# Will this change to a Trainium2 kernel pass its check?

The kernel runs 3 model parts in a row (ditxl, bertb, codegen350) on the 8 cores of one Trainium2 chip. It is written with Tile and Bass and kept as a source tree under src/, which a build step joins into one file. The check builds it, runs it in the instruction-level simulator with the race detector on, and compares the outputs with a reference. The source before the change passes.

## The change

~~~diff
--- a/src/bertb/attn.py
+++ b/src/bertb/attn.py
@@ -34,7 +34,7 @@
     return c.a.bank(3 + half)[0:MY_T, 0 : 6 * (E + 1)].rearrange("p (h e) -> p h e", h=6)
 def mix_pe(c, half):
     if half == 0:
-        c.pe.wait_ge(c.s.bv_in, 48)
+        c.pe.wait_ge(c.s.bv_in, 16)
     c.pe.wait_ge(c.s.bt_ev, 3 * half + 3)
     for s in range(3):
         for i in range(6):
--- a/src/bertb/layer.py
+++ b/src/bertb/layer.py
@@ -2,10 +2,12 @@
 from src.bertb import attn, loads, mlp, proj, qkv
 from src.codegen350 import loads as codegen, prep
 from src.ditxl import mlp as ditxl
-SENDS = 16
+SENDS = 18
 PE = "S0 S1 S2 S3 T0 S4 T1 S5 T2 X0 T3 T4 T5 X1"
 DVE = "S0 S1 S2 T0 S3 T1 S4 T2 S5 T3 X0 T4 T5 X1"
 def run(c):
+    loads.vectors(c)
+    qkv.values_sp(c)
     loads.late(c)
     codegen.run(c)
     qkv.pool(c)
@@ -23,7 +25,6 @@
     prep.keys_pe(c, range(0, 6))
     mlp.columns_pe(c)
     prep.keys_pe(c, range(6, 12))
-    qkv.values(c)
     for m in range(6):
         attn.exp_act(c, m)
     mlp.up_act(c)
--- a/src/bertb/loads.py
+++ b/src/bertb/loads.py
@@ -10,16 +10,16 @@
 def early(c):
     w = {n: c.x[f"bertb_w_{n}"][:, :].rearrange("(k p) c -> p k c", p=128) for n in ("q", "k", "v", "o", "up")}
     c.sp.wait_ge(c.s.q_pe, 10)
+    c.sp.wait_ge(c.s.m_pe, 3)
+    c.sp.wait_ge(c.s.rx_h2c, PER_SEND)
     for i, n in enumerate("qkv"):
         issue(c, AT[n], c.a["bw_qkv"][:, i, :, :], w[n])
     issue(c, AT["o"], c.a["bw_o"][:], w["o"])
-    c.sp.wait_ge(c.s.m_pe, 3)
-    c.sp.wait_ge(c.s.rx_h2, PER_SEND)
     issue(c, AT["up"], c.a["bw_up"][:], w["up"])
-def late(c):
+def vectors(c):
     for n in VECTORS:
         issue(c, AT[n], c.a[n][:], c.x[f"bertb_{KEYS[n]}"][:].partition_broadcast(MY_T))
+def late(c):
     c.sp.wait_ge(c.s.rx_k, PER_SEND)
-    c.sp.wait_ge(c.s.rx_v, PER_SEND)
     issue(c, AT["down"], c.a["bw_down"][:], c.x["bertb_w_down"][:, :].rearrange("(k p) c -> p k c", p=128))
 
--- a/src/bertb/plan.py
+++ b/src/bertb/plan.py
@@ -13,7 +13,7 @@
     ]],
     "act": [[
         ("dy_stays", (128, 1152), BF),
-        ("bxT", (128, KT * MY_T), BF), ("bqT", (128, KT, 64), BF), ("bkT", (128, KT * MY_T), BF), ("bv", (MY_T, D), BF),
+        ("bxT", (128, KT * MY_T), BF), ("bqT", (128, KT, 64), BF), ("bkT", (128, KT * MY_T), BF), ("bv", (MY_T, HEADS, E + 1), BF),
         ("bnmax", (128, 6), F32), ("brinv", (MY_T, HEADS), F32), ("bmixT", (128, KT * MY_T), BF),
         ("bx1", (MY_T, D), F32), ("bt", (MY_T, D), F32), ("bxn", (MY_T, D), BF), ("bx1T", (128, KT * MY_T), BF), ("bhidT", (128, HM * MY_T), BF),
         ("bst", (MY_T, 24), F32), ("bmv", (MY_T, 2), F32), ("brstd", (MY_T, 1), F32),
--- a/src/bertb/qkv.py
+++ b/src/bertb/qkv.py
@@ -3,7 +3,7 @@
 from src.common.arena import BF
 from src.common.blocks import by_tiles, transposes
 from src.common.stream import landed
-from src.bertb.config import CHUNK, COL_K, COL_Q, D, HEADS, KT, MY_T, SCALE
+from src.bertb.config import CHUNK, COL_K, COL_Q, D, E, HEADS, KT, MY_T, SCALE
 from src.bertb.loads import AT
 ALU = mybir.AluOpType
 def columns(c, first, n):
@@ -11,7 +11,7 @@
 def tiles(ap):
     return ap.rearrange("p (m t) -> p m t", t=MY_T)
 def v_all(c):
-    return c.a.dram("bv_dram", (8 * MY_T, D), BF)
+    return c.a.dram("bv_dram", (8 * MY_T, HEADS * (E + 1)), BF)
 def pe(c):
     a, s, pe = c.a, c.s, c.pe
     pe.wait_ge(s.f_dve, 2)
@@ -42,26 +42,27 @@
     for n in (0, 1):
         v.wait_ge(s.bq_pe, 3 + n)
         at = slice(CHUNK * n, CHUNK * n + CHUNK)
-        v.tensor_tensor(a["bv"][:, at], a.bank(3 + n)[0:MY_T, 0:CHUNK], a["bbv"][:, at], ALU.add).then_inc(s.bq_dve, 1)
+        ps, bias = (t.rearrange("p (h e) -> p h e", e=E) for t in (a.bank(3 + n)[0:MY_T, 0:CHUNK], a["bbv"][:, at]))
+        v.tensor_tensor(a["bv"][:, 6 * n : 6 * n + 6, 0:E], ps, bias, ALU.add).then_inc(s.bq_dve, 1)
     v.wait_ge(s.bq_pe, 5)
     v.wait_ge(s.b_pool, 1)
     v.scalar_tensor_tensor(a["bqT"][:, :, 0:MY_T], tiles(a.bank(2)[:, 0 : KT * MY_T]), SCALE, columns(c, COL_Q, KT), op0=ALU.mult, op1=ALU.add).then_inc(s.bq_dve, 1)
 def pool(c):
     a, s, g = c.a, c.s, c.pool
     g.memset(a["bqT"][:], 0.0)
-    g.memset(a["bv_all"][:, :, :, 64:65], 1.0).then_inc(s.b_pool, 1)
+    g.memset(a["bv"][:, :, E : E + 1], 1.0).then_inc(s.b_pool, 1)
     g.wait_ge(s.bq_dve, 2)
     exchange.gather(c, a["bkT_all"][:], a["bkT"][:], s.rx_k)
     g.wait_ge(s.bq_dve, 4)
-    exchange.send(c, v_all(c)[:, :], a["bv"][:], s.rx_v, repeat="R p f -> S (R p) f")
+    g.wait_ge(s.b_pool, 1)
+    exchange.send(c, v_all(c)[:, :], a["bv"][:].rearrange("p h e -> p (h e)"), s.rx_v, repeat="R p f -> S (R p) f")
+    g.wait_ge(s.rx_k, exchange.PER_SEND)
+    g.wait_ge(s.rx_v, exchange.PER_SEND)
 def residual(c):
     a, g, s = c.a, c.pool, c.s
     g.wait_ge(*landed(c, AT["bbo"]))
     g.tensor_tensor(a["bx1"][:], a["dy"][0:MY_T, 0:D], a["bbo"][:], ALU.add).then_inc(s.b_pool, 1)
-def values(c):
-    c.act.wait_ge(c.s.rx_v, exchange.PER_SEND)
-    c.act.wait_ge(c.s.b_pool, 1)
-    for s in range(3):
-        src = v_all(c)[128 * s : 128 * s + 128, :].rearrange("p (h e) -> p h e", h=HEADS)
-        c.act.dma_start(out=c.a["bv_all"][:, s, :, 0:64], in_=src).then_inc(c.s.bv_in, 16)
+def values_sp(c):
+    c.sp.wait_ge(c.s.rx_v, exchange.PER_SEND)
+    c.sp.dma_start(out=c.a["bv_all"][:], in_=v_all(c)[:, :].rearrange("(s p) (h e) -> p s h e", p=128, h=HEADS)).then_inc(c.s.bv_in, 16)
 
--- a/src/codegen350/layer.py
+++ b/src/codegen350/layer.py
@@ -1,5 +1,5 @@
 from src.codegen350 import attn, mlp, prep, qkv
-SENDS = 18
+SENDS = 20
 def run(c):
     qkv.pool(c)
     mlp.pool(c)
--- a/src/ditxl/layer.py
+++ b/src/ditxl/layer.py
@@ -2,7 +2,7 @@
 from src.common.order import steps
 from src.bertb import loads as bertb
 from src.ditxl import attn, gates, ln1, loads, mlp, mod, proj, qkv
-SENDS = 11
+SENDS = 13
 ATTN_PE = "Q0 Q1 S0 S1 Q2 T0 S2 Q3 T1 S3 V0 V1 T2 S4 V2 V3 T3 S5 V4 V5 T4 S6 T5 S7 M X0 T6 S8 T7 S9 T8 S10 T9 S11 T10 T11 X1"
 ATTN_ACT = "Q0 E0 Q2 E1 E2 V0 V1 E3 V2 V3 E4 V4 V5 E5 E6 E7 E8 E9 E10 E11"
 ATTN_DVE = "Q1 S0 S1 T0 S2 Q3 T1 S3 T2 S4 T3 S5 T4 S6 T5 S7 M X0 T6 S8 T7 S9 T8 S10 N T9 S11 T10 T11 X1"
@@ -27,9 +27,9 @@
     gates.pool(c)
     attn.mix_send(c, 1)
     proj.pool_residual(c)
+    mlp.pad(c)
     proj.pool_rstd(c)
     proj.send(c)
-    mlp.pad(c)
     mlp.residual(c)
     mlp.down_send(c)
     c.pool.wait_ge(c.s.tx, SENDS * c.pool.remote_dma_broadcast_local_sem_inc)
--- a/src/ditxl/mlp.py
+++ b/src/ditxl/mlp.py
@@ -9,21 +9,30 @@
     return slice(CHUNK * n, CHUNK * n + CHUNK)
 def up_pe(c):
     h2 = c.a["dh2_all"][:].rearrange("p r (k t) -> p r k t", k=KT)
+    def product(n, k):
+        m, half = divmod(n, 2)
+        w = c.a["dw_up"][:, k, 128 * m : 128 * m + HT[m]]
+        return c.pe.matmul(c.a.bank(n % 8)[0 : HT[m], 0:CHUNK], w, h2[:, 4 * half : 4 * half + 4, k, :], start=k == 0, stop=k == KT - 1)
     c.pe.wait_ge(*landed(c, AT["w_up"]))
-    c.pe.wait_ge(c.s.rx_h2, exchange.PER_SEND)
+    c.pe.wait_ge(c.s.p_dve, 7)
+    c.pe.wait_ge(c.s.p_act, 2)
+    for piece, rx in enumerate((c.s.rx_h2a, c.s.rx_h2b, c.s.rx_h2c)):
+        c.pe.wait_ge(rx, exchange.PER_SEND)
+        if piece < 2:
+            for k in range(3 * piece, 3 * piece + 3):
+                for n in range(8):
+                    product(n, k)
     for n in range(10):
-        m, half = divmod(n, 2)
-        if n >= 4:
-            c.pe.wait_ge(c.s.u_act, n - 3)
-        for k in range(KT):
-            w = c.a["dw_up"][:, k, 128 * m : 128 * m + HT[m]]
-            last = c.pe.matmul(c.a.bank(n % 4)[0 : HT[m], 0:CHUNK], w, h2[:, 4 * half : 4 * half + 4, k, :], start=k == 0, stop=k == KT - 1)
+        if n >= 8:
+            c.pe.wait_ge(c.s.u_act, n - 7)
+        for k in range(6 if n < 8 else 0, KT):
+            last = product(n, k)
         last.then_inc(c.s.u_pe, 1)
 def up_act(c):
     for n in range(10):
         m, half = divmod(n, 2)
         c.act.wait_ge(c.s.u_pe, n + 1)
-        ps = c.a.bank(n % 4)[0 : HT[m], 0:CHUNK].rearrange("p (r c t) -> p r c t", r=4, c=6)
+        ps = c.a.bank(n % 8)[0 : HT[m], 0:CHUNK].rearrange("p (r c t) -> p r c t", r=4, c=6)
         out = c.a["dhidT"][0 : HT[m], m, :].rearrange("p (c r t) -> p r c t", c=6, r=8)[:, 4 * half : 4 * half + 4]
         bias = c.a["cols"][0 : HT[m], COL_UP + m : COL_UP + m + 1]
         c.act.activation(out, ps, AF.Gelu_apprx_tanh, bias=bias).then_inc(c.s.u_act, 1)
--- a/src/ditxl/proj.py
+++ b/src/ditxl/proj.py
@@ -6,6 +6,7 @@
 from src.ditxl.loads import AT
 ALU, AF = mybir.AluOpType, mybir.ActivationFunctionType
 HALVES = (range(0, 5), range(5, KT))
+PIECES = (6, 7, 4)
 def at(n):
     return slice(CHUNK * n, CHUNK * n + CHUNK)
 def tile(k):
@@ -28,12 +29,25 @@
             last = c.pe.matmul(a.bank(1 + n)[0:MY_T, 0:CHUNK], a["dmixT"][:, tile(k)], a["dw_o"][:, k, at(n)], start=k == 0, stop=k == KT - 1)
         last.then_inc(s.p_pe, 1)
     c.pe.wait_ge(s.g_act, 6)
-    for i, ks in enumerate(HALVES):
-        for k in ks:
-            if k % 3 == 0:
-                c.pe.wait_ge(s.p_dve, 3 + k // 3)
-            last = transposes(c.nc, turned(c, 6 + i, ks)[:, tile(k - ks[0])], [a["dxn2"][:, 128 * k : 128 * k + 128]], a["perm"])
+    for n in range(3):
+        c.pe.wait_ge(s.p_dve, 3 + n)
+        ins = [a["dxn2"][:, 128 * k : 128 * k + 128] for k in range(3 * n, 3 * n + 3)]
+        for i, t in enumerate(ins):
+            last = transposes(c.nc, piece_bank(c, n)[:, tile(i)], [t], a["perm"])
         last.then_inc(s.p_pe, 1)
+def piece_bank(c, n):
+    return c.a.bank16(PIECES[n])[:, 0 : 3 * MY_T]
+def piece_out(c, n):
+    a = c.a
+    (c.act if n == 1 else c.dve).wait_ge(c.s.p_pe, 6 + n)
+    for i in range(3):
+        k = 3 * n + i
+        gain, bias = a["dmod"][:, 36 + k : 37 + k], a["dmod"][:, 27 + k : 28 + k]
+        if n == 1:
+            last = c.act.activation(a["dh2T"][:, tile(k)], piece_bank(c, n)[:, tile(i)], AF.Identity, bias=bias, scale=gain)
+        else:
+            last = c.dve.tensor_scalar(a["dh2T"][:, tile(k)], piece_bank(c, n)[:, tile(i)], gain, bias, op0=ALU.mult, op1=ALU.add)
+    last.then_inc(c.s.p_act if n == 1 else c.s.p_dve, 1)
 def pool_residual(c):
     c.pool.wait_ge(c.s.g_act, 3)
     for n in ("bo", "own1", "own0"):
@@ -62,22 +76,16 @@
     v.wait_ge(s.p_pool, 2)
     for n in range(3):
         norms.shift_scale(c.nc, a["dxn2"][:, at(n)], a["dx1"][:, at(n)], mv[:, 0:1], a["drstd"][0:MY_T, 0:1]).then_inc(s.p_dve, 1)
-    v.wait_ge(s.p_pe, 6)
-    for k in HALVES[0]:
-        gain, bias = a["dmod"][:, 36 + k : 37 + k], a["dmod"][:, 27 + k : 28 + k]
-        last = v.tensor_scalar(a["dh2T"][:, tile(k)], turned(c, 6, HALVES[0])[:, tile(k)], gain, bias, op0=ALU.mult, op1=ALU.add)
-    last.then_inc(s.p_dve, 1)
+    piece_out(c, 0)
+    piece_out(c, 2)
 def act(c):
     a, s = c.a, c.s
     c.act.wait_ge(s.p_pe, 2)
     c.act.copy(a["dmixT"][:, 5 * MY_T :], turned(c, 5, HALVES[1])).then_inc(s.p_act, 1)
-    c.act.wait_ge(s.p_pe, 7)
-    for k in HALVES[1]:
-        gain, bias = a["dmod"][:, 36 + k : 37 + k], a["dmod"][:, 27 + k : 28 + k]
-        last = c.act.activation(a["dh2T"][:, tile(k)], turned(c, 7, HALVES[1])[:, tile(k - 5)], AF.Identity, bias=bias, scale=gain)
-    last.then_inc(s.p_act, 1)
+    piece_out(c, 1)
 def send(c):
-    c.pool.wait_ge(c.s.p_dve, 6)
-    c.pool.wait_ge(c.s.p_act, 2)
-    exchange.gather(c, c.a["dh2_all"][:], c.a["dh2T"][:], c.s.rx_h2)
+    for n, (sem, count, rx) in enumerate(((c.s.p_dve, 6, c.s.rx_h2a), (c.s.p_act, 2, c.s.rx_h2b), (c.s.p_dve, 7, c.s.rx_h2c))):
+        c.pool.wait_ge(sem, count)
+        at = slice(3 * MY_T * n, 3 * MY_T * n + 3 * MY_T)
+        exchange.gather(c, c.a["dh2_all"][:, :, at], c.a["dh2T"][:, at], rx)
 
~~~

## Review

The change puts the new values_sp before loads.late at the head of bertb's run, splits rx_h2 into rx_h2a, rx_h2b and rx_h2c, and moves bv_all to one SP load. Which lines of src set, wait on or place rx_h2, rx_k, rx_v, bv_in, b_pool, bv_all and the vector loads?

~~~text
$ grep -rnE 'rx_h2|rx_k|rx_v|bv_in|b_pool|bv_all|bv_dram|"bv"|loads\.|bertb\.(early|late)|SENDS|PER_SEND|turned|SLOT' src
src/ditxl/proj.py:13:def turned(c, bank, ks):
src/ditxl/proj.py:18:    c.pe.wait_ge(s.rx_mix, 2 * exchange.PER_SEND)
src/ditxl/proj.py:21:        transposes(c.nc, turned(c, 4 + i, ks), [mix[:, 128 * k : 128 * k + 128] for k in ks], a["id_b"]).then_inc(s.p_pe, 1)
src/ditxl/proj.py:35:            last = transposes(c.nc, turned(c, 6 + i, ks)[:, tile(k - ks[0])], [a["dxn2"][:, 128 * k : 128 * k + 128]], a["perm"])
src/ditxl/proj.py:50:    v.tensor_copy(a["dmixT"][:, 0 : 5 * MY_T], turned(c, 4, HALVES[0])).then_inc(s.p_dve, 1)
src/ditxl/proj.py:68:        last = v.tensor_scalar(a["dh2T"][:, tile(k)], turned(c, 6, HALVES[0])[:, tile(k)], gain, bias, op0=ALU.mult, op1=ALU.add)
src/ditxl/proj.py:73:    c.act.copy(a["dmixT"][:, 5 * MY_T :], turned(c, 5, HALVES[1])).then_inc(s.p_act, 1)
src/ditxl/proj.py:77:        last = c.act.activation(a["dh2T"][:, tile(k)], turned(c, 7, HALVES[1])[:, tile(k - 5)], AF.Identity, bias=bias, scale=gain)
src/ditxl/proj.py:82:    exchange.gather(c, c.a["dh2_all"][:], c.a["dh2T"][:], c.s.rx_h2)
src/ditxl/layer.py:5:SENDS = 11
src/ditxl/layer.py:10:    loads.first(c)
src/ditxl/layer.py:11:    bertb.early(c)
src/ditxl/layer.py:35:    c.pool.wait_ge(c.s.tx, SENDS * c.pool.remote_dma_broadcast_local_sem_inc)
src/ditxl/mlp.py:13:    c.pe.wait_ge(c.s.rx_h2, exchange.PER_SEND)
src/ditxl/mlp.py:75:    c.pe.wait_ge(c.s.rx_rs, 6 * exchange.PER_SEND)
src/ditxl/mod.py:59:    v.wait_ge(rx, exchange.PER_SEND)
src/ditxl/loads.py:5:NAMES = ["x3", "cond", "cond16", "mod", "mod16", "x4", *ROWS, "x5", "x0", "x1", "x2", "wq", "wk", "wv", "mod_b", "mod16_b", "bv"]
src/ditxl/loads.py:42:    load("bv", a["dbv"][:], x["ditxl_b_v"][:].partition_broadcast(128))
src/ditxl/qkv.py:50:    c.pool.wait_ge(*landed(c, AT["bv"]))
src/schedule.py:7:from src.common.exchange import PER_SEND
src/schedule.py:17:    with section(c, "bertb", late=[(c.s.rx_y, PER_SEND, "dy_all"), (c.s.rx_y1, PER_SEND, "by_all")]):
src/common/exchange.py:1:PER_SEND = 16
src/bertb/proj.py:44:    v.wait_ge(s.b_pool, 2)
src/bertb/proj.py:46:    v.wait_ge(s.b_pool, 3)
src/bertb/proj.py:57:    norms.rstd(c, a["brstd"][:], a["bmv"][:, 1:2], EPS).then_inc(s.b_pool, 1)
src/bertb/proj.py:67:    last.then_inc(s.b_pool, 1)
src/bertb/layer.py:5:SENDS = 16
src/bertb/layer.py:9:    loads.late(c)
src/bertb/layer.py:17:    c.pool.wait_ge(c.s.tx, SENDS * c.pool.remote_dma_broadcast_local_sem_inc)
src/bertb/mlp.py:40:    v.wait_ge(s.b_pool, 4)
src/bertb/mlp.py:46:    v.wait_ge(s.b_pool, 5)
src/bertb/mlp.py:51:    v.wait_ge(s.b_pool, 6)
src/bertb/mlp.py:58:    norms.rstd(c, a["brstd"][:], a["bmv"][:, 1:2], EPS).then_inc(s.b_pool, 1)
src/bertb/mlp.py:60:    norms.rstd(c, a["brstd"][:], a["bmv"][:, 1:2], EPS).then_inc(s.b_pool, 1)
src/bertb/attn.py:10:        c.pe.wait_ge(c.s.rx_k, exchange.PER_SEND)
src/bertb/attn.py:37:        c.pe.wait_ge(c.s.bv_in, 48)
src/bertb/attn.py:43:            last = c.pe.matmul(mix_bank(c, half)[:, i, :], c.a["bpT"][:, h // 2, at : at + MY_T], c.a["bv_all"][:, s, h, :], start=s == 0 and i == 0, stop=s == 2, skip_group_check=True)
src/bertb/plan.py:11:        ("bkT_all", (128, 8, KT * MY_T), BF), ("bv_all", (128, 3, HEADS, E + 1), BF),
src/bertb/plan.py:16:        ("bxT", (128, KT * MY_T), BF), ("bqT", (128, KT, 64), BF), ("bkT", (128, KT * MY_T), BF), ("bv", (MY_T, D), BF),
src/bertb/loads.py:1:from src.common.exchange import PER_SEND
(68 lines in all)
~~~

The search listed 40 of 68 lines: mix_pe waits 48 on bv_in at line 37 of src/bertb/attn.py, and src/schedule.py passes late entries (semaphore, count, tile name) to section at line 17. How does src/schedule.py join the sections?

~~~text
$ cat -n src/schedule.py | sed -n '1,80p'
1	from src.bertb import layer as bertb
2	from src.bertb.plan import PLAN as BERTB
3	from src.codegen350 import layer as codegen350
4	from src.codegen350.plan import PLAN as CODEGEN350
5	from src.common import consts
6	from src.common.arena import Arena
7	from src.common.exchange import PER_SEND
8	from src.common.order import Ctx, section
9	from src.ditxl import layer as ditxl
10	from src.ditxl.plan import PLAN as DITXL
11	def program(tc, ins, outs):
12	    nc = tc.nc
13	    a = Arena(nc, [consts.PLAN, DITXL, BERTB, CODEGEN350])
14	    c = Ctx(tc, a, ins)
15	    with section(c, "ditxl"):
16	        ditxl.run(c)
17	    with section(c, "bertb", late=[(c.s.rx_y, PER_SEND, "dy_all"), (c.s.rx_y1, PER_SEND, "by_all")]):
18	        bertb.run(c)
19	    y = outs[0]
20	    nc.sync.dma_start(out=y[384:768, :].rearrange("(r i) d -> i r d", i=48), in_=a["dy_all"][0:48, :, :])
21	    nc.sync.dma_start(out=y[0:384, :].rearrange("(r i) d -> i r d", i=48), in_=a["dy_all"][48:96, :, :])
22	    with section(c, "codegen350"):
23	        codegen350.run(c)
24	    nc.sync.dma_start(out=outs[1][:, :].rearrange("(r i) d -> i r d", i=48), in_=a["by_all"][:])
25	    nc.sync.dma_start(out=outs[2][:, :], in_=a["cy"][:])
~~~

The search did not show how a gather or send travels or what orders one sender's buffers. What do src/common/exchange.py's gather and send wait on and increment?

~~~text
$ cat -n src/common/exchange.py | sed -n '1,80p'
1	PER_SEND = 16
2	def send(c, out, src, rx, **how):
3	    return c.pool.remote_dma_broadcast_einops(out, src, rx, c.s.tx, **how)
4	def gather(c, out, src, rx):
5	    return send(c, out, src, rx, repeat="R p f -> S p R f")
6	def all_to_all(c, out, src, rx):
7	    return send(c, out, src, rx, rearrange="R p S f -> S p R f")
8	WORLD = [list(range(8))]
9	def tile_broadcast(tc, out, src, **how):
10	    with tc.collective(replica_groups=WORLD, shared_outs=[out], sems=1) as cc:
11	        inc = cc.remote_dma_broadcast_einops(out, src, remote_sem=cc.sems[0], **how)
12	        cc.wait_inc(cc.sems[0], inc, acquire=[out])
13	def tile_gather(tc, out, src):
14	    tile_broadcast(tc, out, src, repeat="R p f -> S p R f")
15	def tile_all_to_all(tc, out, src):
16	    tile_broadcast(tc, out, src, rearrange="R p S f -> S p R f")
~~~

Those lines show that each send is given rx and the sender's tx, with PER_SEND = 16, and that send and gather write no wait themselves; src/schedule.py runs ditxl, then bertb, then codegen350 in sections. Hazards: SP order around the wait on rx_v, piece banks 6, 7, 4, and SENDS totals. In which order do the engines run in ditxl?

~~~text
$ cat -n src/ditxl/layer.py | sed -n '1,80p'
1	from src.common import consts
2	from src.common.order import steps
3	from src.bertb import loads as bertb
4	from src.ditxl import attn, gates, ln1, loads, mlp, mod, proj, qkv
5	SENDS = 11
6	ATTN_PE = "Q0 Q1 S0 S1 Q2 T0 S2 Q3 T1 S3 V0 V1 T2 S4 V2 V3 T3 S5 V4 V5 T4 S6 T5 S7 M X0 T6 S8 T7 S9 T8 S10 T9 S11 T10 T11 X1"
7	ATTN_ACT = "Q0 E0 Q2 E1 E2 V0 V1 E3 V2 V3 E4 V4 V5 E5 E6 E7 E8 E9 E10 E11"
8	ATTN_DVE = "Q1 S0 S1 T0 S2 Q3 T1 S3 T2 S4 T3 S5 T4 S6 T5 S7 M X0 T6 S8 T7 S9 T8 S10 N T9 S11 T10 T11 X1"
9	def run(c):
10	    loads.first(c)
11	    bertb.early(c)
12	    pool(c)
13	    pe(c)
14	    act(c)
15	    dve(c)
16	def pool(c):
17	    consts.make(c)
18	    qkv.ones(c)
19	    for n in range(2):
20	        ln1.tile_pool(c, n)
21	    mod.first_send(c)
22	    for n in range(2, 6):
23	        ln1.tile_pool(c, n)
24	    qkv.value_pool(c)
25	    mod.second_send(c)
26	    attn.mix_send(c, 0)
27	    gates.pool(c)
28	    attn.mix_send(c, 1)
29	    proj.pool_residual(c)
30	    proj.pool_rstd(c)
31	    proj.send(c)
32	    mlp.pad(c)
33	    mlp.residual(c)
34	    mlp.down_send(c)
35	    c.pool.wait_ge(c.s.tx, SENDS * c.pool.remote_dma_broadcast_local_sem_inc)
36	def pe(c):
37	    mod.first_pe(c)
38	    mod.pack_pe(c)
39	    ln1.columns_pe(c)
40	    steps(c, ATTN_PE, {"Q": qkv.pair_pe, "V": qkv.value_pe, "S": attn.scores_pe, "T": attn.turn_pe, "M": mod.second_pe, "X": attn.mix_pe})
41	    gates.pe(c, (6, 7))
42	    proj.pe(c)
43	    mlp.up_pe(c)
44	    mlp.down_pe(c)
45	    mlp.sum_pe(c)
46	def act(c):
47	    mod.silu_act(c)
48	    for n in range(6):
49	        ln1.tile_act(c, n)
50	    ln1.columns_out(c, (2, 5, 8), True)
51	    steps(c, ATTN_ACT, {"Q": qkv.pair_out, "V": qkv.value_out, "E": attn.exp_act})
52	    gates.act(c, (6, 7))
53	    proj.act(c)
54	    mlp.up_act(c)
55	    mlp.down_act(c)
56	def dve(c):
57	    mod.silu_dve(c)
58	    for n in range(2):
59	        ln1.tile_dve(c, n)
60	    mod.first_dve(c)
61	    mod.pack_dve(c)
62	    for n in range(2, 6):
63	        ln1.tile_dve(c, n)
64	    mod.total(c, 0, 18, "dmod_all", c.s.rx_mod)
65	    ln1.columns_out(c, (0, 1, 3, 4, 6, 7), False)
66	    table = {"Q": qkv.pair_out, "S": attn.max_dve, "T": attn.turn_dve, "M": mod.second_dve, "X": attn.mix_dve}
67	    table["N"] = lambda c: mod.total(c, 18, 54, "dmod_all2", c.s.rx_mod2)
68	    steps(c, ATTN_DVE, table)
69	    proj.dve(c)
70	    mlp.down_dve(c)
71	    mlp.sum_dve(c)
~~~

ditxl's engine order was shown: Pool now runs pad ahead of pool_rstd, and gates use banks 6 and 7 before proj.pe. What banks, counters and waits do the unchanged lines of src/ditxl/proj.py use around the piece reads?

~~~text
$ cat -n src/ditxl/proj.py | sed -n '1,80p'
1	from concourse import mybir
2	from src.common import exchange, norms
3	from src.common.blocks import transposes
4	from src.common.stream import landed
5	from src.ditxl.config import CHUNK, EPS, KT, MY_T
6	from src.ditxl.loads import AT
7	ALU, AF = mybir.AluOpType, mybir.ActivationFunctionType
8	HALVES = (range(0, 5), range(5, KT))
9	def at(n):
10	    return slice(CHUNK * n, CHUNK * n + CHUNK)
11	def tile(k):
12	    return slice(MY_T * k, MY_T * k + MY_T)
13	def turned(c, bank, ks):
14	    return c.a.bank16(bank)[:, 0 : MY_T * len(ks)]
15	def pe(c):
16	    a, s = c.a, c.s
17	    mix = a["dmix_all"][:].rearrange("p r f -> p (r f)")
18	    c.pe.wait_ge(s.rx_mix, 2 * exchange.PER_SEND)
19	    c.pe.wait_ge(s.t_ev, 12)
20	    for i, ks in enumerate(HALVES):
21	        transposes(c.nc, turned(c, 4 + i, ks), [mix[:, 128 * k : 128 * k + 128] for k in ks], a["id_b"]).then_inc(s.p_pe, 1)
22	    c.pe.wait_ge(s.s_exp, 12)
23	    c.pe.wait_ge(*landed(c, AT["wo"]))
24	    for n in range(3):
25	        for k in range(KT):
26	            if n == 0 and k in (0, 5):
27	                c.pe.wait_ge(s.p_act if k else s.p_dve, 1)
28	            last = c.pe.matmul(a.bank(1 + n)[0:MY_T, 0:CHUNK], a["dmixT"][:, tile(k)], a["dw_o"][:, k, at(n)], start=k == 0, stop=k == KT - 1)
29	        last.then_inc(s.p_pe, 1)
30	    c.pe.wait_ge(s.g_act, 6)
31	    for i, ks in enumerate(HALVES):
32	        for k in ks:
33	            if k % 3 == 0:
34	                c.pe.wait_ge(s.p_dve, 3 + k // 3)
35	            last = transposes(c.nc, turned(c, 6 + i, ks)[:, tile(k - ks[0])], [a["dxn2"][:, 128 * k : 128 * k + 128]], a["perm"])
36	        last.then_inc(s.p_pe, 1)
37	def pool_residual(c):
38	    c.pool.wait_ge(c.s.g_act, 3)
39	    for n in ("bo", "own1", "own0"):
40	        c.pool.wait_ge(*landed(c, AT[n]))
41	    c.pool.tensor_tensor(c.a["dx1"][:], c.a["dgate2"][:], c.a["dbo"][:], ALU.mult)
42	    c.pool.drain()
43	    c.pool.tensor_tensor(c.a["dx1"][:], c.a["dx1"][:], c.a["dx_own"][:], ALU.add).then_inc(c.s.p_pool, 1)
44	def pool_rstd(c):
45	    c.pool.wait_ge(c.s.p_dve, 2)
46	    norms.rstd(c, c.a["drstd"][0:MY_T, 0:1], c.a["dmv"][0:MY_T, 0, 1:2], EPS).then_inc(c.s.p_pool, 1)
47	def dve(c):
48	    a, s, v = c.a, c.s, c.dve
49	    v.wait_ge(s.p_pe, 1)
50	    v.tensor_copy(a["dmixT"][:, 0 : 5 * MY_T], turned(c, 4, HALVES[0])).then_inc(s.p_dve, 1)
51	    v.wait_ge(s.p_pool, 1)
52	    st, mv = a["dst"][0:MY_T, 0, :], a["dmv"][0:MY_T, 0, :]
53	    for n in range(3):
54	        v.wait_ge(s.p_pe, 3 + n)
55	        v.tensor_tensor(a["dtmp"][:], a.bank(1 + n)[0:MY_T, 0:CHUNK], a["dgate2"][:, at(n)], ALU.mult)
56	        v.drain()
57	        v.tensor_tensor(a["dx1"][:, at(n)], a["dtmp"][:], a["dx1"][:, at(n)], ALU.add)
58	        v.drain()
59	        v.bn_stats(st[:, 6 * n : 6 * n + 6], a["dx1"][:, at(n)])
60	    v.drain()
61	    v.bn_aggr(mv, st).then_inc(s.p_dve, 1)
62	    v.wait_ge(s.p_pool, 2)
63	    for n in range(3):
64	        norms.shift_scale(c.nc, a["dxn2"][:, at(n)], a["dx1"][:, at(n)], mv[:, 0:1], a["drstd"][0:MY_T, 0:1]).then_inc(s.p_dve, 1)
65	    v.wait_ge(s.p_pe, 6)
66	    for k in HALVES[0]:
67	        gain, bias = a["dmod"][:, 36 + k : 37 + k], a["dmod"][:, 27 + k : 28 + k]
68	        last = v.tensor_scalar(a["dh2T"][:, tile(k)], turned(c, 6, HALVES[0])[:, tile(k)], gain, bias, op0=ALU.mult, op1=ALU.add)
69	    last.then_inc(s.p_dve, 1)
70	def act(c):
71	    a, s = c.a, c.s
72	    c.act.wait_ge(s.p_pe, 2)
73	    c.act.copy(a["dmixT"][:, 5 * MY_T :], turned(c, 5, HALVES[1])).then_inc(s.p_act, 1)
74	    c.act.wait_ge(s.p_pe, 7)
75	    for k in HALVES[1]:
76	        gain, bias = a["dmod"][:, 36 + k : 37 + k], a["dmod"][:, 27 + k : 28 + k]
77	        last = c.act.activation(a["dh2T"][:, tile(k)], turned(c, 7, HALVES[1])[:, tile(k - 5)], AF.Identity, bias=bias, scale=gain)
78	    last.then_inc(s.p_act, 1)
79	def send(c):
80	    c.pool.wait_ge(c.s.p_dve, 6)
~~~

The counts check: p_pe is 5 before piece 0, p_dve is 5 before piece 0 and ends at 7, p_act ends at 2. Open: down_pe may write banks 4 to 7 that up now fills. Which banks and waits do down_pe, pad and the other lines of src/ditxl/mlp.py use?

~~~text
$ cat -n src/ditxl/mlp.py | sed -n '1,80p'
1	from concourse import mybir
2	from src.common import exchange
3	from src.common.stream import landed
4	from src.ditxl.config import CHUNK, COL_UP, HT, KT, MY_T
5	from src.ditxl.loads import AT
6	ALU, AF = mybir.AluOpType, mybir.ActivationFunctionType
7	DOWN = (4, 5, 6, 7, 0, 1)
8	def at(n):
9	    return slice(CHUNK * n, CHUNK * n + CHUNK)
10	def up_pe(c):
11	    h2 = c.a["dh2_all"][:].rearrange("p r (k t) -> p r k t", k=KT)
12	    c.pe.wait_ge(*landed(c, AT["w_up"]))
13	    c.pe.wait_ge(c.s.rx_h2, exchange.PER_SEND)
14	    for n in range(10):
15	        m, half = divmod(n, 2)
16	        if n >= 4:
17	            c.pe.wait_ge(c.s.u_act, n - 3)
18	        for k in range(KT):
19	            w = c.a["dw_up"][:, k, 128 * m : 128 * m + HT[m]]
20	            last = c.pe.matmul(c.a.bank(n % 4)[0 : HT[m], 0:CHUNK], w, h2[:, 4 * half : 4 * half + 4, k, :], start=k == 0, stop=k == KT - 1)
21	        last.then_inc(c.s.u_pe, 1)
22	def up_act(c):
23	    for n in range(10):
24	        m, half = divmod(n, 2)
25	        c.act.wait_ge(c.s.u_pe, n + 1)
26	        ps = c.a.bank(n % 4)[0 : HT[m], 0:CHUNK].rearrange("p (r c t) -> p r c t", r=4, c=6)
27	        out = c.a["dhidT"][0 : HT[m], m, :].rearrange("p (c r t) -> p r c t", c=6, r=8)[:, 4 * half : 4 * half + 4]
28	        bias = c.a["cols"][0 : HT[m], COL_UP + m : COL_UP + m + 1]
29	        c.act.activation(out, ps, AF.Gelu_apprx_tanh, bias=bias).then_inc(c.s.u_act, 1)
30	def down_pe(c):
31	    c.pe.wait_ge(*landed(c, AT["w_down"]))
32	    c.pe.wait_ge(*landed(c, AT["w_down64"]))
33	    c.pe.wait_ge(c.s.u_act, 10)
34	    c.pe.wait_ge(c.s.d_pool, 2)
35	    for q in range(18):
36	        piece, n = divmod(q, 3)
37	        if q >= 6:
38	            c.pe.wait_ge(*((c.s.d_act, piece - 1) if n == 1 else (c.s.d_dve, 2 * piece - 3 + n // 2)))
39	        for m in range(5):
40	            hid = c.a["dhidT"][:, m, 128 * piece : 128 * piece + 128]
41	            last = c.pe.matmul(c.a.bank(DOWN[q % 6])[:, 0:CHUNK], hid, c.a["dw_down"][:, m, at(n)], start=m == 0, stop=m == 4)
42	        last.then_inc(c.s.d_pe, 1)
43	def down_dve(c):
44	    for q in range(18):
45	        piece, n = divmod(q, 3)
46	        if n != 1:
47	            c.dve.wait_ge(c.s.d_pe, q + 1)
48	            c.dve.tensor_copy(c.a["dsend"][:, piece, at(n)], c.a.bank(DOWN[q % 6])[:, 0:CHUNK]).then_inc(c.s.d_dve, 1)
49	def down_act(c):
50	    for piece in range(6):
51	        q = 3 * piece + 1
52	        c.act.wait_ge(c.s.d_pe, q + 1)
53	        c.act.copy(c.a["dsend"][:, piece, at(1)], c.a.bank(DOWN[q % 6])[:, 0:CHUNK]).then_inc(c.s.d_act, 1)
54	def down_send(c):
55	    for piece in range(6):
56	        c.pool.wait_ge(c.s.d_dve, 2 * piece + 2)
57	        c.pool.wait_ge(c.s.d_act, piece + 1)
58	        exchange.send(c, c.a["drecv"][piece::6, :, :], c.a["dsend"][:, piece, :], c.s.rx_rs, rearrange="R (S p) f -> S p R f")
59	def pad(c):
60	    c.pool.drain()
61	    c.pool.memset(c.a["dw_down"][64:128, 4, :], 0.0).then_inc(c.s.d_pool, 1)
62	    c.pool.wait_ge(c.s.v_pe, 4)
63	    c.pool.memset(c.a["dhidT"][64:128, 4, :], 0.0).then_inc(c.s.d_pool, 1)
64	    c.pool.drain()
65	def residual(c):
66	    c.pool.wait_ge(*landed(c, AT["bd"]))
67	    c.pool.wait_ge(c.s.p_dve, 5)
68	    c.pool.wait_ge(c.s.g_act, 6)
69	    c.pool.tensor_tensor(c.a["dgate2"][:], c.a["dgate5"][:], c.a["dbd"][:], ALU.mult)
70	    c.pool.drain()
71	    c.pool.tensor_tensor(c.a["dx1"][:], c.a["dx1"][:], c.a["dgate2"][:], ALU.add).then_inc(c.s.f_pool, 1)
72	def sum_pe(c):
73	    c.pe.wait_ge(c.s.d_dve, 12)
74	    c.pe.wait_ge(c.s.d_act, 6)
75	    c.pe.wait_ge(c.s.rx_rs, 6 * exchange.PER_SEND)
76	    for n in range(3):
77	        for r in range(8):
78	            last = c.pe.matmul(c.a.bank(2 + n)[0:MY_T, 0:CHUNK], c.a["id_b"][0:MY_T, 0:MY_T], c.a["drecv"][:, r, at(n)], start=r == 0, stop=r == 7)
79	        last.then_inc(c.s.f_pe, 1)
80	def sum_dve(c):
~~~

down_pe waits on u_act 10 (line 33), so up's readers of banks 4 to 7 are done before its writes. pad, now earlier, clears rows 64 to 128 of dw_down[:, 4, :] before its wait on v_pe 4, and those of dhidT[:, 4, :] after it. Which tiles does the plan place near dw_down, dhidT, dh2T and dh2_all?

~~~text
$ cat -n src/ditxl/plan.py | sed -n '1,80p'
1	from src.common.arena import BF, F32
2	from src.ditxl.config import CHUNK, D, E, HID, KT, MY_E, MY_T, T
3	PLAN = {
4	    "r1": [[("dw_mod", (128, 6 * D), BF), ("dw_mod16", (16, 6 * D), BF)]],
5	    "r2": [[("dx", (128, 6, D), BF), ("dhT", (128, KT, T), BF)]],
6	    "r3": [[("dw_qkv", (128, KT, 3, MY_E), BF)]],
7	    "r4": [[("dw_o", (128, KT, D), BF)], [("drecv", (MY_T, 8, D), BF)]],
8	    "r5": [[("dw_up", (128, KT, HID), BF), ("dw_down", (128, 5, D), BF)], [("dy_all", (MY_T, 8, D), BF)]],
9	    "r6": [
10	        [("dqk", (72, 2, 2, T), BF), ("dv", (128, 6, 2, E + 1), BF), ("dpT", (128, 2, 6, T), BF), ("dp", (128, 4, T), BF)],
11	        [("dh2_all", (128, 8, KT * MY_T), BF), ("dhidT", (128, 5, T), BF), ("dsend", (128, 6, D), BF)],
12	    ],
13	    "kt": [[("dg_rep", (128, 18, MY_T), BF), ("dgap", (128, 576), BF),
14	            ("dgate2", (MY_T, D), F32), ("dgate5", (MY_T, D), F32), ("dx1", (MY_T, D), F32)]],
15	    "act": [[
16	        ("dy", (MY_T, D), BF),
17	        ("dcond", (128, 2), BF), ("dtanh", (128, 2), F32), ("dsilu", (128, 2), BF),
18	        ("dmod_part", (128, 54), F32), ("dmod_all", (128, 8, 18), F32), ("dmod_all2", (128, 8, 36), F32), ("dmod", (128, 54), F32),
19	        ("dst", (128, 6, 18), F32), ("dmv", (128, 6, 2), F32), ("drstd", (128, 6), F32), ("dnb", (128, 6), F32), ("dbq", (72, 2), F32),
20	        ("dnmax", (128, 12), F32), ("drinv", (MY_T, 16), F32), ("dbv", (128, MY_E), BF),
21	        ("dx_own", (MY_T, D), BF), ("dbo", (MY_T, D), BF), ("dbd", (MY_T, D), BF),
22	        ("dxn2", (MY_T, D), BF), ("dmix", (MY_T, 8, MY_E), BF), ("dmix_all", (MY_T, 8, MY_E), BF),
23	        ("dmixT", (128, KT * MY_T), BF), ("dh2T", (128, KT * MY_T), BF),
24	        ("dtmp", (MY_T, CHUNK), F32),
25	    ]],
26	}
~~~

The ditxl plan lays dhidT beside dh2_all in r6, over dpT, so v_pe 4 matters; dy_all lies over dw_up in r5. In which regions do bertb's tiles bw_qkv, bw_o, bw_up, bv_all and the vectors lie, and against which ditxl tiles?

~~~text
$ cat -n src/bertb/plan.py | sed -n '1,40p'
1	from src.common.arena import BF, F32
2	from src.bertb.config import D, E, HEADS, HM, KT, MY_T
3	VECTORS = ("bbv", "bbo", "bga", "bba", "bbd", "bgm", "bbm")
4	PLAN = {
5	    "r1": [[("bw_up", (128, KT, HM * 128), BF)]],
6	    "r2": [[("bw_qkv", (128, 3, KT, D), BF)]],
7	    "r3": [[("bw_o", (128, KT, D), BF)]],
8	    "r4": [[("by_all", (MY_T, 8, D), BF), ("bxT3_all", (128, 8, KT * MY_T), BF)]],
9	    "r6": [[("bw_down", (128, HM, D), BF)]],
10	    "kt": [[
11	        ("bkT_all", (128, 8, KT * MY_T), BF), ("bv_all", (128, 3, HEADS, E + 1), BF),
12	        ("bp", (128, 6, 384), BF), ("bpT", (128, 6, 384), BF), ("bmix", (MY_T, D), BF),
13	    ]],
14	    "act": [[
15	        ("dy_stays", (128, 1152), BF),
16	        ("bxT", (128, KT * MY_T), BF), ("bqT", (128, KT, 64), BF), ("bkT", (128, KT * MY_T), BF), ("bv", (MY_T, D), BF),
17	        ("bnmax", (128, 6), F32), ("brinv", (MY_T, HEADS), F32), ("bmixT", (128, KT * MY_T), BF),
18	        ("bx1", (MY_T, D), F32), ("bt", (MY_T, D), F32), ("bxn", (MY_T, D), BF), ("bx1T", (128, KT * MY_T), BF), ("bhidT", (128, HM * MY_T), BF),
19	        ("bst", (MY_T, 24), F32), ("bmv", (MY_T, 2), F32), ("brstd", (MY_T, 1), F32),
20	        *((n, (MY_T, D), BF) for n in VECTORS),
21	        ("by", (MY_T, D), BF), ("bxT3", (128, KT * MY_T), BF),
22	    ]],
23	}
~~~

Bertb places bw_up, bw_qkv and bw_o in r1 to r3, clear of dh2T; bv grows from 2D = 1536 to 2*12*65 = 1560 bytes a partition if E is 64, shifting act's later tiles. How does order fence sections?

~~~text
$ grep -rnE . src/common/order.py
1:from contextlib import contextmanager
2:def steps(c, order, table):
3:    for step in order.split():
4:        f = table[step[0]]
5:        f(c, int(step[1:])) if step[1:] else f(c)
6:@contextmanager
7:def section(c, name, late=()):
8:    done = {}
9:    c.a.used.clear()
10:    with c.tc.tile_critical(name=name, done=done):
11:        yield
12:        for n, engine in (("pe", c.pe), ("act", c.act), ("dve", c.dve), ("pool", c.pool)):
13:            engine.drain().then_inc(getattr(c.s, f"end_{name}_{n}"), 1)
14:        late = {n: (sem, count) for sem, count, n in late}
15:        used = [t[:] for n, t in c.a.used.items() if n not in late] + [c.a.psum[:]]
16:        for n in ("pe", "act", "dve", "pool"):
17:            done[getattr(c.s, f"end_{name}_{n}"), 1] = used
18:        for n, key in late.items():
19:            done[key] = [c.a[n][:]]
20:class Sems:
21:    def __init__(self, tc):
22:        self.__dict__["tc"] = tc
23:    def __getattr__(self, name):
24:        self.__dict__[name] = self.tc.alloc_semaphore(f"k_{name}", fresh=name.startswith("rx"))
25:        return self.__dict__[name]
26:class Ctx:
27:    def __init__(self, tc, arena, ins):
28:        self.tc, self.nc, self.a, self.x = tc, tc.nc, arena, ins
29:        self.pe, self.act, self.dve, self.pool, self.sp = tc.nc.tensor, tc.nc.scalar, tc.nc.vector, tc.nc.gpsimd, tc.nc.sync
30:        self.s = Sems(tc)
31:        self.ring = [getattr(self.s, f"load{i}") for i in range(24)]
~~~

How are the arena's region offsets and sizes computed, and is there a ceiling or an alignment that 24 more bytes in act could break?

~~~text
$ cat -n src/common/arena.py | sed -n '1,80p'
1	from concourse import mybir
2	BF, F32 = mybir.dt.bfloat16, mybir.dt.float32
3	SIZE = {BF: 2, F32: 4}
4	BANK = 512
5	FIRST = 16512
6	SIZES = {"const": 8192, "r1": 36864, "r2": 27648, "r3": 9216, "r4": 20736, "r5": 21888, "r6": 36864, "act": 30720, "kt": 20480}
7	REGIONS, _at = {}, FIRST
8	for _name, _bytes in SIZES.items():
9	    REGIONS[_name] = (_at, _bytes)
10	    _at += _bytes
11	class Arena:
12	    def __init__(self, nc, plans):
13	        self.nc, self.where, self.made, self.used = nc, {}, {}, {}
14	        for plan in plans:
15	            for region, tenants in plan.items():
16	                base, size = REGIONS[region]
17	                for tenant in tenants:
18	                    at = 0
19	                    for name, shape, dtype in tenant:
20	                        assert name not in self.where, name
21	                        self.where[name] = (base + at, shape, dtype)
22	                        n = SIZE[dtype]
23	                        for d in shape[1:]:
24	                            n *= d
25	                        at += -(-n // 32) * 32
26	                    assert at <= size, (region, [t[0] for t in tenant], at, size)
27	        slab = nc.alloc_sbuf_tensor("arena", [128, sum(SIZES.values()) // 2], BF)
28	        assert nc.sbuf_base <= FIRST + sum(SIZES.values()) + 32, (nc.sbuf_base, slab)
29	        self.psum = nc.alloc_psum_tensor("psum", [128, 8 * BANK], F32)
30	    def __getitem__(self, name):
31	        if name not in self.made:
32	            offset, shape, dtype = self.where[name]
33	            self.made[name] = self.nc.alloc_sbuf_tensor_at(name, list(shape), dtype, offset=offset)
34	        self.used[name] = self.made[name]
35	        return self.made[name]
36	    def dram(self, name, shape, dtype):
37	        if name not in self.made:
38	            self.made[name] = self.nc.dram_tensor(name, list(shape), dtype)
39	        self.used[name] = self.made[name]
40	        return self.made[name]
41	    def bank(self, i, n=1):
42	        return self.psum[:, i * BANK : (i + n) * BANK]
43	    def bank16(self, i, n=1):
44	        return self.bank(i, n).bitcast(BF)
~~~

Arena aligns tiles to 32 and asserts the region size; act has 30720 bytes. Section ends on PE, Act, DVE and Pool. Open: pad's v_pe 4, the m_pe 3 and bq_dve counts, and codegen350 tiles sharing act or kt. Which lines increment or await those counts, and which regions do the plans use?

~~~text
$ grep -rnE 'v_pe|d_pool|m_pe|bq_dve|\("c[a-z0-9_]+", \(|^    "(act|kt)"|def landed|return c.ring|def issue' src
src/ditxl/layer.py:45:    mlp.sum_pe(c)
src/ditxl/mlp.py:34:    c.pe.wait_ge(c.s.d_pool, 2)
src/ditxl/mlp.py:61:    c.pool.memset(c.a["dw_down"][64:128, 4, :], 0.0).then_inc(c.s.d_pool, 1)
src/ditxl/mlp.py:62:    c.pool.wait_ge(c.s.v_pe, 4)
src/ditxl/mlp.py:63:    c.pool.memset(c.a["dhidT"][64:128, 4, :], 0.0).then_inc(c.s.d_pool, 1)
src/ditxl/mlp.py:72:def sum_pe(c):
src/ditxl/attn.py:55:        last.then_inc(c.s.v_pe, 1)
src/ditxl/attn.py:58:        c.dve.wait_ge(c.s.v_pe, 2 * h + half + 1)
src/ditxl/plan.py:13:    "kt": [[("dg_rep", (128, 18, MY_T), BF), ("dgap", (128, 576), BF),
src/ditxl/plan.py:15:    "act": [[
src/ditxl/mod.py:30:    last.then_inc(c.s.m_pe, 1)
src/ditxl/mod.py:40:    transposes(c.nc, c.a.bank16(1)[:, 0:152], [c.a["rows"][:], c.a["rows2"][:]], c.a["id_b"]).then_inc(c.s.m_pe, 1)
src/ditxl/mod.py:42:    c.dve.wait_ge(c.s.m_pe, 1)
src/ditxl/mod.py:49:    c.dve.wait_ge(c.s.m_pe, 2)
src/ditxl/mod.py:69:    c.dve.wait_ge(c.s.m_pe, 3)
src/common/stream.py:1:def landed(c, i):
src/common/stream.py:2:    return c.ring[i % len(c.ring)], 16 * (i // len(c.ring) + 1)
src/common/stream.py:3:def issue(c, i, out, src):
src/common/consts.py:8:        ("cols", (128, 128), F32),
src/common/consts.py:10:        ("shift", (48, 96), BF), ("rows2", (24, 128), BF), ("cols2", (128, 24), F32),
src/bertb/attn.py:9:        c.pe.wait_ge(c.s.bq_dve, 5)
src/bertb/attn.py:44:    last.then_inc(c.s.bm_pe, 1)
src/bertb/attn.py:46:    c.dve.wait_ge(c.s.bm_pe, half + 1)
src/bertb/plan.py:10:    "kt": [[
src/bertb/plan.py:14:    "act": [[
src/bertb/loads.py:16:    c.sp.wait_ge(c.s.m_pe, 3)
src/bertb/qkv.py:26:    pe.wait_ge(s.bq_dve, 1)
src/bertb/qkv.py:38:    v.tensor_copy(a["bxT"][:], a.bank16(0)[:, 0 : KT * MY_T]).then_inc(s.bq_dve, 1)
src/bertb/qkv.py:40:    v.tensor_tensor(tiles(a["bkT"][:]), tiles(a.bank(1)[:, 0 : KT * MY_T]), columns(c, COL_K, KT), ALU.add).then_inc(s.bq_dve, 1)
src/bertb/qkv.py:45:        v.tensor_tensor(a["bv"][:, at], a.bank(3 + n)[0:MY_T, 0:CHUNK], a["bbv"][:, at], ALU.add).then_inc(s.bq_dve, 1)
src/bertb/qkv.py:48:    v.scalar_tensor_tensor(a["bqT"][:, :, 0:MY_T], tiles(a.bank(2)[:, 0 : KT * MY_T]), SCALE, columns(c, COL_Q, KT), op0=ALU.mult, op1=ALU.add).then_inc(s.bq_dve, 1)
src/bertb/qkv.py:53:    g.wait_ge(s.bq_dve, 2)
src/bertb/qkv.py:55:    g.wait_ge(s.bq_dve, 4)
src/codegen350/layer.py:13:    mlp.sum_pe(c)
src/codegen350/mlp.py:46:def sum_pe(c):
src/codegen350/attn.py:72:    last.then_inc(s.cv_pe, 1)
src/codegen350/attn.py:77:    last.then_inc(s.cv_pe, 1)
src/codegen350/attn.py:84:    last.then_inc(s.cv_pe, 1)
src/codegen350/attn.py:87:    v.wait_ge(s.cv_pe, 1)
src/codegen350/attn.py:92:    v.wait_ge(s.cv_pe, 2)
(54 lines in all)
~~~

v_pe 4 is the last mix half (src/ditxl/attn.py line 55) and b_pool keeps one first increment. bertb's act tenant grows by 32 after bv, and by and bxT3 lie at its end. Which codegen350 tiles share act or kt with bertb?

~~~text
$ cat -n src/codegen350/plan.py | sed -n '1,60p'
1	from src.codegen350.config import B, D, GROUPS, HALF, HM, KT
2	from src.common.arena import BF, F32
3	PLAN = {
4	    "r1": [[("ckT", (128, GROUPS, 128), BF), ("crot", (128, 4, 32, 16), F32), ("cwq2", (128, 2, KT, 128), BF)]],
5	    "r2": [[("ck", (128, HALF, 2, 128), BF)]],
6	    "r3": [[("cw", (128, 3, KT, 128), BF), ("ccos", (128, 16), BF), ("csin", (128, 16), BF)]],
7	    "r5": [[("dy_all_stays", (128, 9216), BF), ("cbd", (B, D), BF)]],
8	    "r6": [[("cv", (128, HALF, 2, 128), BF)]],
9	    "kt": [[("cw_up", (128, KT, 512), BF), ("cw_down", (128, HM, D), BF), ("cw_o", (128, 2, D), BF)]],
10	    "act": [[
11	        ("chT", (128, KT, B), BF), 
12	        ("cqb", (128, 2, 2, HALF, 2), BF), ("cprod", (64, 2, 2, HALF), F32), ("cs", (128, 2, GROUPS), F32),
13	        ("cnmax", (GROUPS, 2), F32), ("cnew", (GROUPS, 2), F32), ("csum", (GROUPS, 2), F32), ("crinv", (GROUPS, 2), F32),
14	        ("cp", (GROUPS, 2, 2, 64), BF), ("cpb", (128, 2, GROUPS, 2), BF), ("cnew_rows", (GROUPS, 2, HALF), F32),
15	        ("cnew_v", (64, 2, B), F32), ("cvn", (64, 2, B), F32), ("cmixT", (128, 2, B), BF), ("chidT", (128, HM, B), BF), ("cpart", (B, 8, 128), BF),
16	        ("crecv", (B, 8, 128), BF), ("cslice", (B, 128), F32), ("call", (B, 8, 128), F32), 
17	        ("cx", (B, D), F32), ("cy", (B, D), BF),
18	    ]],
19	}
~~~

The codegen350 plan was read: its act list begins at chT with no pad, and kt holds cw_up, cw_down and cw_o; the sizes B, HALF and GROUPS were not shown, so its end against by in act stays open.

## Verdict

1. The change splits the h2 gather into three, spreads ditxl's up product over eight banks, and sends V with its ones column for one SP load.
2. Piece banks 6, 7, 4: g_act 6 and p_dve 3 precede their writes. p_pe is 5 beforehand, so piece n signals 6+n. up_pe waits p_dve 7 and p_act 2, covering the piece readers; down_pe waits u_act 10 before its banks.
3. Peers write dh2_all over dqk, dv and dpT, but their pieces follow rx_mix 32 in proj.pe, which needs both mix sends of this core.
4. pad runs earlier; dhidT lies over dpT, and v_pe 4 is the last mix half. It needs nothing from the later Pool work.
5. SP issues vectors before waiting on rx_v, so bbv does not wait on rx_v. Pool sends before its new waits on rx_k and rx_v. These show no cycle.
6. bv: Pool's ones and DVE's values take disjoint columns; the send waits bq_dve 4 and b_pool 1. One load adds 16 to bv_in, as mix_pe awaits.
7. SENDS rises by two in each of the three layers, matching one send becoming three.
8. The heaviest risk is placement in act: bv adds 32 aligned bytes, and the region likely still fits. Open: codegen350's loads in kt, stream.issue, the semaphore supply and bank 0's earlier reader; these are likely harmless.

Forecast: passes.

## The check

~~~text
tile_stack_ditxl_bertb_codegen350.py: 37 modules, 1585 lines
Relative error of output 0 in the simulator: 2.482e-03
Relative error of output 1 in the simulator: 4.501e-03
Relative error of output 2 in the simulator: 6.046e-03
1 passed
~~~

## What the pass rests on

The changed kernel passed, with relative errors 2.482e-03, 4.501e-03 and 6.046e-03. Eight banks are now written before up_pe waits on rx_h2c, and bank 4 also holds piece 2. Does the check fail when up_pe's wait on p_dve 7 is taken away?

The wait on p_dve 7 in up_pe keeps PE from starting product 4 in bank 4 before DVE has read piece 2 of the transposed dxn2 from that bank. The wait on rx_h2a follows only p_dve 6 on each sender, and the wait on p_act 2 covers piece 1, so neither orders DVE's reads of piece 2. Without the wait, PE's write to bank 4 and DVE's read of it are unordered, and the race detector should report a data race in PSUM.

~~~diff
--- a/src/ditxl/mlp.py
+++ b/src/ditxl/mlp.py
@@ -14,7 +14,6 @@
         w = c.a["dw_up"][:, k, 128 * m : 128 * m + HT[m]]
         return c.pe.matmul(c.a.bank(n % 8)[0 : HT[m], 0:CHUNK], w, h2[:, 4 * half : 4 * half + 4, k, :], start=k == 0, stop=k == KT - 1)
     c.pe.wait_ge(*landed(c, AT["w_up"]))
-    c.pe.wait_ge(c.s.p_dve, 7)
     c.pe.wait_ge(c.s.p_act, 2)
     for piece, rx in enumerate((c.s.rx_h2a, c.s.rx_h2b, c.s.rx_h2c)):
         c.pe.wait_ge(rx, exchange.PER_SEND)
~~~

A RaceCondition on PSUM bank 4 is likely between PE's matmul in up_pe and DVE's tensor_scalar in piece_out for piece 2, raised while ditxl runs.

~~~text
tile_stack_ditxl_bertb_codegen350.py: 37 modules, 1584 lines
E   concourse.bass_interp.WorkerRaceCondition: Worker process crashed during simulation: 1 (exit code 1), 3 (exit code 1), 4 (exit code 1), 5 (exit code 1)
E   Worker 1 raised bass_rust.PsumBankConflict: PSUM bank conflict (core 0): PE WRITE(psum) and the earlier DVE READ(psum) both use PSUM bank 4, partitions 0-31, and nothing orders them: the earlier instruction is DVE instruction #108 and engine PE is only synchronized with DVE instructions through #105. Two engines may not access one 2048-byte PSUM bank within the same 32-partition quadrant at the same time, reads included and whether or not their bytes overlap (here partitions 0-127 on DVE and 0-127 on PE): the bank is one single-ported RAM per partition and the hardware does not arbitrate. On trn2 the NEFF runs to completion and NRT reports TRAINIUM_NC_ERROR_TYPE_PSUM_COLLISION (NRT_EXEC_COMPLETED_WITH_ERR, code 1004), a colliding read can return corrupted data and a colliding Activation or DVE write is mostly dropped; measured for every pairing of a PE write, an Activation read or write and a DVE read or write in one block, clean across quadrants and across banks. Order the two with a semaphore wait, or put them on different banks. (neuron-cc's scheduler fences such pairs, in a p
E   Prior Instruction I-1558 : DVE TensorScalarPtr out=[dt.bfloat16@timed_kernel/dh2T_317_set+768:[[864, 128], [1, 96]]] in=[dt.bfloat16@psum_set+4288:[[8192, 128], [1, 96]], dt.float32@timed_kernel/dmod_275_set+44:[[54, 128], [1, 1]], dt.float32@timed_kernel/dmod_275_set+35:[[54, 128], [1, 1]]] op0=AluOpType.mult reverse0=False op1=AluOpType.add reverse1=False apply_transpose=False is_tensor_scalar_addr=False is_scalar_tensor_tensor=False is_tensor_tensor_scan=False negate_second_output=False  update:S[k_p_dve]++1 layer=timed_kernel
E   Current Instruction I-1014 :  PE Matmult out=[dt.float32@psum_set+2048:[[4096, 128], [1, 384]]] in=[dt.bfloat16@timed_kernel/dh2_all_316_set:[[6912, 128], [864, 4], [1, 96]], dt.bfloat16@timed_kernel/dw_up_155_set+256:[[5184, 128], [1, 128]]] start_tensor_calc=True stop_tensor_calc=False tile_size=(128, 128) tile_position=(0, 0)  layer=timed_kernel
E   Prior READ AP: PhysicalAccessPattern(ap=[[8192, 128], [1, 96]], offset=4288, dtype=dt.bfloat16, dynamic_ap_info=None, memref='psum', memsetref='psum_set', shape_register=None, bass_ap=None)
E   Current WRITE AP: PhysicalAccessPattern(ap=[[4096, 128], [1, 384]], offset=2048, dtype=dt.float32, dynamic_ap_info=None, memref='psum', memsetref='psum_set', shape_register=None, bass_ap=None)
E   Prior Instruction Traceback:
E     File "test_sim_stack_ditxl_bertb_codegen350.py", line 1161, in test_tile_stack_ditxl_bertb_codegen350
E       _rtest()
E     File "test_sim_stack_ditxl_bertb_codegen350.py", line 867, in test_tile_stack_ditxl_bertb_codegen350
E       _ret = tile_stack_ditxl_bertb_codegen350_kernel(tc, ins, outs)
E     File "src/main.py:7, in tile_stack_ditxl_bertb_codegen350_kernel
E       schedule__program(tc, ins, outs)
E     File "src/schedule.py:16, in schedule__program
E       ditxl_layer__run(c)
E     File "src/ditxl/layer.py:15, in ditxl_layer__run
E       ditxl_layer__dve(c)
E     File "src/ditxl/layer.py:69, in ditxl_layer__dve
E       ditxl_proj__dve(c)
E     File "src/ditxl/proj.py:80, in ditxl_proj__dve
E       ditxl_proj__piece_out(c, 2)
E     File "src/ditxl/proj.py:49, in ditxl_proj__piece_out
E       last = c.dve.tensor_scalar(a["dh2T"][:, ditxl_proj__tile(k)], ditxl_proj__piece_bank(c, n)[:, ditxl_proj__tile(i)], gain, bias, op0=ditxl_proj__ALU.mult, op1=ditxl_proj__ALU.add)
E   Current Instruction Traceback:
E     File "test_sim_stack_ditxl_bertb_codegen350.py", line 1161, in test_tile_stack_ditxl_bertb_codegen350
E       _rtest()
E     File "test_sim_stack_ditxl_bertb_codegen350.py", line 867, in test_tile_stack_ditxl_bertb_codegen350
E       _ret = tile_stack_ditxl_bertb_codegen350_kernel(tc, ins, outs)
E     File "src/main.py:7, in tile_stack_ditxl_bertb_codegen350_kernel
E       schedule__program(tc, ins, outs)
E     File "src/schedule.py:16, in schedule__program
E       ditxl_layer__run(c)
E     File "src/ditxl/layer.py:13, in ditxl_layer__run
E       ditxl_layer__pe(c)
E     File "src/ditxl/layer.py:43, in ditxl_layer__pe
E       ditxl_mlp__up_pe(c)
E     File "src/ditxl/mlp.py:23, in ditxl_mlp__up_pe
E       product(n, k)
E     File "src/ditxl/mlp.py:15, in product
E       return c.pe.matmul(c.a.bank(n % 8)[0 : ditxl_config__HT[m], 0:ditxl_config__CHUNK], w, h2[:, 4 * half : 4 * half + 4, k, :], start=k == 0, stop=k == ditxl_config__KT - 1)
E   (The other workers' errors are in this exception's `raised`, and on stderr.)
1 failed
~~~

## Why

In src/ditxl/mlp.py, up_pe now starts products in eight PSUM banks, among them bank 4, from which DVE reads piece 2 of the transposed dxn2 (piece_out, src/ditxl/proj.py). The wait on p_dve 7 puts those reads first, and the changed kernel passed. With that wait alone removed, worker 1 raised PsumBankConflict: nothing ordered PE's matmul write in bank 4 after DVE's tensor_scalar read. The runs do not isolate the single bv_all load, the earlier pad or the SENDS totals.

In these runs, the kernel failed where up_pe wrote bank 4 with nothing ordering it after DVE's read of piece 2, and held where p_dve 7 ordered the two; in the source before the change, up_pe used banks 0 to 3 and the transposed dxn2 banks 6 and 7.

Read before the verdict: src/schedule.py:1-80, src/common/exchange.py:1-80, src/ditxl/layer.py:1-80, src/ditxl/proj.py:1-80, src/ditxl/mlp.py:1-80, src/ditxl/plan.py:1-80, src/bertb/plan.py:1-40, src/common/arena.py:1-80, src/codegen350/plan.py:1-60.
